# Will this change to a Trainium2 kernel pass its check?

The kernel runs 3 model parts in a row (pe, gru, lumina) on the 8 cores of one Trainium2 chip. It is written with Tile and Bass and kept as a source tree under src/, which a build step joins into one file. The check builds it, runs it in the instruction-level simulator with the race detector on, and compares the outputs with a reference. The source before the change passes.

## The change

~~~diff
--- a/src/gru/section.py
+++ b/src/gru/section.py
@@ -36,8 +36,8 @@
             if step + 1 < c.STEPS:
                 drive.share(nc, a, t, s, step + 1, 1)
                 down_e(nc, a, t, s, e, 7)
-                warm(nc, a, t, 0 if step < 2 else 4)
             recur.turn_state(nc, a, t, k, s, step, "on")
+            warm(nc, a, t, 2 if step < 4 else 0)
         out.last(nc, a, t, s)
         s.dn.wait(nc.sync, 1)
         tk |= l_load.gate_up(nc, t, ins, stream)
--- a/src/pe/attention.py
+++ b/src/pe/attention.py
@@ -6,22 +6,28 @@
 AX = mybir.AxisListType
 BLOCKS = (512, 768, 1024, 0, 256)
 Q, PER = 256, 5
-PAIRS = (0, 4, 6)
+PAIRS = (6, 0, 4)
 AB = ("A", "B")
 FLOOR, UNSAFE = 2.0**-60, 2.0**-58
 def head(h):
     return slice(64 * h, 64 * h + 64)
+def pair_of(n):
+    if n < PER:
+        return (0, 4)[n % 2], n - 2
+    return PAIRS[(n - PER) % 3], n - 3 if n > PER else -1
 def scores(nc, a, t, s, n):
-    b, pair = n // PER, PAIRS[n % 3]
-    s.ex.wait(nc.tensor, n - 2)
+    b, (pair, before) = n // PER, pair_of(n)
+    s.ex.wait(nc.tensor, before + 1)
     if n == 0:
+        s.ro.wait(nc.tensor, 10)
+        s.nq.wait(nc.tensor, 2)
+        s.fr.wait(nc.tensor, 3)
+        s.ht.wait(nc.tensor, 10)
+    if n == 1:
+        s.t1.wait(nc.tensor, 5)
+    if n == PER:
         s.ro.wait(nc.tensor, 12)
         s.nq.wait(nc.tensor, 3)
-        s.ht.wait(nc.tensor, 10)
-        s.fr.wait(nc.tensor, 3)
-    if n == 1:
-        s.t1.wait(nc.tensor, 6)
-    if n == 2:
         s.vv.wait(nc.tensor, 5)
     q = slice(BLOCKS[b], BLOCKS[b] + Q)
     for kt in range(2):
@@ -33,14 +39,15 @@
     s.kb.wait(nc.scalar, 5)
     s.st2.wait(nc.scalar, n + 1)
     s.po.wait(nc.scalar, n - 2)
-    s.ex.up(nc.scalar.activation(t["PT"][:, n % 3, :], a.bank(PAIRS[n % 3], 1024), AF.Exp, bias=t["ksm"][:, 7:8], scale=c.SCALE))
+    s.ex.up(nc.scalar.activation(t["PT"][:, n % 3, :], a.bank(pair_of(n)[0], 1024), AF.Exp, bias=t["ksm"][:, 7:8], scale=c.SCALE))
 def weigh(nc, a, t, s, n):
     b = n // PER
     s.ex.wait(nc.tensor, n + 1)
     if n % PER == 0:
         s.nd.wait(nc.tensor, 2 * b - 2)
-        s.vv.wait(nc.tensor, 5)
         s.nk.wait(nc.tensor, 3)
+        s.nq.wait(nc.tensor, 3 if b else 0)
+    s.vv.wait(nc.tensor, 5 if n == PER - 1 else 4)
     for kt in range(2):
         j = 2 * (n % PER) + kt
         for h in range(2):
@@ -79,11 +86,12 @@
     s.fm.up(v.tensor_reduce(out=t["fm"][0:1, 6:7], in_=row, axis=AX.X, op=ALU.min))
     s.fm.wait(v, 7)
     s.fm.up(v.tensor_scalar(t["flag"][:, :], t["fm"][0:1, 6:7], UNSAFE, None, ALU.is_le))
-def programs(nc, a, t, k, s):
+def programs(nc, a, t, k, s, late):
     steps = PER * len(BLOCKS)
     for n in range(2):
         scores(nc, a, t, s, n)
     for n in range(steps):
+        late(n)
         if n + 2 < steps:
             scores(nc, a, t, s, n + 2)
         exponentials(nc, a, t, s, n)
--- a/src/pe/front.py
+++ b/src/pe/front.py
@@ -4,28 +4,22 @@
 from src.pe import attention, ln_a, load, proj, qkv
 from src.pe import config as c
 PE = """H12 T0 H3 T1 H2 B K0 T2 Q0 V0 T3 V1 x0 y0 c0 c1 c2 T4 c3 c4 c5 T5 K1 Q1 T6 k0 q0 T7 k1 V2 x1 T8 q1 y1 V3 T9
-        K2 V4 k2 Q2 x2 q2 y2"""
-ACT = "T0 W T1 B K0 T2 Q0 D0 V0 T3 V1 D1 c0 c1 c2 T4 y0 c3 c4 c5 T5 K1 Q1 T6 T7 V2 T8 y1 V3 T9 K2 V4 Q2 y2"
+        K2 x2 k2"""
+ACT = "T0 W T1 B K0 T2 Q0 D0 V0 T3 V1 D1 c0 c1 c2 T4 y0 c3 c4 c5 T5 K1 Q1 T6 T7 V2 T8 y1 V3 T9 K2"
 DVE = """S0 G0 S1 N0 G1 A W S2 N1 G2 S3 N2 G3 S4 N3 G4 F0 x0 y0 S5 N4 G5 X0 S6 N5 G6 S7 N6 G7 S8 N7 G8 S9 N8 G9 F1 x1 y1
-         k0 q0 N9 X1 k1 q1 x2 k2 X2 Z y2 q2"""
+         k0 q0 N9 X1 k1 q1 x2 X2 Z k2"""
+LATE = (("V4", "V4", ""), ("Q2", "Q2", "y2"), ("y2 q2", "y2", "q2"))
 UNIT = {"K": lambda g: 2 * g, "Q": lambda g: 2 * g + 1}
 NORM = {"x": "K", "y": "Q"}
 def steps(order):
     for step in order.split():
         yield step[0], int(step[1:] or 0)
 def section(tc, a, t, k, ins, stream):
-    nc = tc.nc
+    nc, tk = tc.nc, {}
     s = Sems(tc, "pf", own="ws fin", pe="bm tr ct pj rt nr pv st2 po fl", act="be ht cd cs qb nq vv ex",
              dve="fr vec st ag hr t1 qc ro sq nk kb cl fm rc nd kl", pool="ve rs wo")
-    done = {}
-    a.used.clear()
-    with tc.tile_critical(name="pe_front", done=done):
-        tk = load.first(nc, t, ins, stream)
-        nc.scalar.preload_act_table_set("natural_log_exp_and_others")
-        tk |= load.second(nc, t, ins, stream, tk)
-        for i in range(c.TILES):
-            ln_a.rstd(nc, t, k, s, i)
-        for op, i in steps(PE):
+    def pe(order):
+        for op, i in steps(order):
             if op == "T":
                 ln_a.transpose(nc, a, t, k, s, i)
             elif op == "B":
@@ -42,7 +36,8 @@
                 qkv.project(nc, a, t, s, UNIT[op](i))
             else:
                 qkv.rotate(nc, a, t, k, s, UNIT[op.upper()](i))
-        for op, i in steps(ACT):
+    def act(order):
+        for op, i in steps(order):
             if op == "D":
                 qkv.duplicate(nc, t, s, stream, tk, i)
             elif op == "W":
@@ -59,7 +54,8 @@
                 qkv.store_norms(nc, a, t, s, 2 * i + 1)
             else:
                 qkv.add_bias(nc, a, t, s, UNIT[op](i))
-        for op, i in steps(DVE):
+    def dve(order):
+        for op, i in steps(order):
             if op == "S":
                 ln_a.stats(nc, t, s, stream, tk, i)
             elif op == "G":
@@ -80,11 +76,25 @@
                 ln_a.scale_weights(nc, t, s, stream, tk, nc.vector, range(3, 8))
             else:
                 qkv.combine(nc, a, t, s, UNIT[op.upper()](i))
-        attention.programs(nc, a, t, k, s)
+    def late(n):
+        for engine, order in zip((pe, act, dve), LATE[n] if n < len(LATE) else ()):
+            engine(order)
+    done = {}
+    a.used.clear()
+    with tc.tile_critical(name="pe_front", done=done):
+        tk.update(load.first(nc, t, ins, stream))
+        nc.scalar.preload_act_table_set("natural_log_exp_and_others")
+        tk.update(load.second(nc, t, ins, stream, tk))
+        for i in range(c.TILES):
+            ln_a.rstd(nc, t, k, s, i)
+        pe(PE)
+        act(ACT)
+        dve(DVE)
+        attention.programs(nc, a, t, k, s, late)
         s.vv.wait(nc.sync, 5)
         s.ro.wait(nc.sync, 12)
         tk["w_down"] = load.down(nc, t, ins, stream, 1)
-        tk |= l_load.modulation(nc, t, ins, stream)
+        tk.update(l_load.modulation(nc, t, ins, stream))
         proj.fold_scale(nc, t, s, stream, tk)
         close(nc, a, s, done, "dve act pe pool")
     return tk
--- a/src/pe/qkv.py
+++ b/src/pe/qkv.py
@@ -3,6 +3,8 @@
 from src.pe import config as c
 AF = mybir.ActivationFunctionType
 ALU = mybir.AluOpType
+def turn_bank(m):
+    return 7 if m == 5 else 4 + m % 2
 def unit(m):
     at, n = c.GROUPS[m // 2]
     return (0 if m % 2 else 1), at, n, ("QA", "QB") if m % 2 else ("KA", "KB")
@@ -53,14 +55,14 @@
     s.qb.wait(nc.tensor, m + 1)
     s.cs.wait(nc.tensor, 6)
     s.t1.wait(nc.tensor, m - 1)
-    s.rt.up(nc.tensor.matmul(a.bank(4 + m % 2, n), lhsT=k.rot, rhs=t["qk0"][:, col, at : at + n], start=True, stop=True))
+    s.rt.up(nc.tensor.matmul(a.bank(turn_bank(m), n), lhsT=k.rot, rhs=t["qk0"][:, col, at : at + n], start=True, stop=True))
 def combine(nc, a, t, s, m):
     col, at, n, names = unit(m)
     cols = slice(at, at + n)
     q, tmp = t["qk0"][:, col, cols], t["rope_tmp"][:, m % 2, 0:n]
     s.cs.wait(nc.vector, 6)
     s.rt.wait(nc.vector, m + 1)
-    s.t1.up(nc.vector.tensor_tensor(out=tmp, in0=a.bank(4 + m % 2, n), in1=t["sinT"][:, cols], op=ALU.mult))
+    s.t1.up(nc.vector.tensor_tensor(out=tmp, in0=a.bank(turn_bank(m), n), in1=t["sinT"][:, cols], op=ALU.mult))
     s.qc.up(nc.vector.tensor_tensor(out=q, in0=q, in1=t["cosT"][:, cols], op=ALU.mult))
     s.qc.wait(nc.vector, m + 1)
     for h, name in enumerate(names):
~~~

## Review

The diff reorders the attention pairs and moves the last projection units (Q2, V4, y2, q2) into the attention loop. The first question, from the hunks of src/pe/attention.py: which banks, tiles and semaphores do scores, exponentials and weigh use?

~~~text
$ cat -n src/pe/attention.py | sed -n '1,80p'
1	from concourse import mybir
2	from src.common import attend
3	from src.pe import config as c
4	AF = mybir.ActivationFunctionType
5	ALU = mybir.AluOpType
6	AX = mybir.AxisListType
7	BLOCKS = (512, 768, 1024, 0, 256)
8	Q, PER = 256, 5
9	PAIRS = (0, 4, 6)
10	AB = ("A", "B")
11	FLOOR, UNSAFE = 2.0**-60, 2.0**-58
12	def head(h):
13	    return slice(64 * h, 64 * h + 64)
14	def scores(nc, a, t, s, n):
15	    b, pair = n // PER, PAIRS[n % 3]
16	    s.ex.wait(nc.tensor, n - 2)
17	    if n == 0:
18	        s.ro.wait(nc.tensor, 12)
19	        s.nq.wait(nc.tensor, 3)
20	        s.ht.wait(nc.tensor, 10)
21	        s.fr.wait(nc.tensor, 3)
22	    if n == 1:
23	        s.t1.wait(nc.tensor, 6)
24	    if n == 2:
25	        s.vv.wait(nc.tensor, 5)
26	    q = slice(BLOCKS[b], BLOCKS[b] + Q)
27	    for kt in range(2):
28	        j = 2 * (n % PER) + kt
29	        for h, x in enumerate(AB):
30	            last = nc.tensor.matmul(a.bank(pair + h, Q, at=Q * kt), lhsT=t["K" + x][:, 128 * j : 128 * j + 128], rhs=t["Q" + x][:, q], start=True, stop=True)
31	    s.st2.up(last)
32	def exponentials(nc, a, t, s, n):
33	    s.kb.wait(nc.scalar, 5)
34	    s.st2.wait(nc.scalar, n + 1)
35	    s.po.wait(nc.scalar, n - 2)
36	    s.ex.up(nc.scalar.activation(t["PT"][:, n % 3, :], a.bank(PAIRS[n % 3], 1024), AF.Exp, bias=t["ksm"][:, 7:8], scale=c.SCALE))
37	def weigh(nc, a, t, s, n):
38	    b = n // PER
39	    s.ex.wait(nc.tensor, n + 1)
40	    if n % PER == 0:
41	        s.nd.wait(nc.tensor, 2 * b - 2)
42	        s.vv.wait(nc.tensor, 5)
43	        s.nk.wait(nc.tensor, 3)
44	    for kt in range(2):
45	        j = 2 * (n % PER) + kt
46	        for h in range(2):
47	            last = nc.tensor.matmul(a.bank(2 + b % 2, Q, at=Q * h), lhsT=t["V"][:, j, 64 * h : 64 * h + 128], rhs=t["PT"][:, n % 3, 512 * h + Q * kt : 512 * h + Q * kt + Q],
48	                                    start=j == 0 and h == 0, stop=j == c.TILES - 1, skip_group_check=True)
49	    s.po.up(last)
50	def slots(t, b, h):
51	    at = BLOCKS[b]
52	    if at < c.FIRST:
53	        return t["send_e"][head(h), at // 64 : at // 64 + 4, :], lambda x: x.rearrange("p (r i) -> p r i", r=4)
54	    step = (at - c.FIRST) // 128
55	    out = t["send_g"][head(h), :, :].rearrange("p r (t i) -> p t r i", t=6)[:, step : step + 2, :, :]
56	    return out, lambda x: x.rearrange("p (t r i) -> p t r i", t=2, r=8)
57	def divide(nc, a, t, s, b):
58	    v, bank = nc.vector, 2 + b % 2
59	    s.po.wait(v, PER * b + PER)
60	    cl, rc = t["cl"][:, b % 2, :], t["rc"][:, b % 2, :]
61	    for h in range(2):
62	        s.cl.up(v.tensor_scalar(cl[head(h)], a.bank(bank, Q, rows=head(1 - h), at=Q * h), FLOOR, None, ALU.max))
63	    s.cl.wait(v, 2 * b + 2)
64	    s.fm.up(v.tensor_reduce(out=t["fm"][:, b : b + 1], in_=cl, axis=AX.X, op=ALU.min))
65	    s.rc.up(v.reciprocal(rc, cl))
66	    s.rc.wait(v, b + 1)
67	    for h in range(2):
68	        out, cut = slots(t, b, h)
69	        s.nd.up(attend.weigh(nc, out, cut(a.bank(bank, Q, rows=head(h), at=Q * h)), cut(rc[head(h)])))
70	def report(nc, a, t, k, s):
71	    v = nc.vector
72	    s.fm.wait(v, 5)
73	    s.fm.up(v.tensor_reduce(out=t["fm"][:, 5:6], in_=t["fm"][:, 0:5], axis=AX.X, op=ALU.min))
74	    s.fm.wait(nc.tensor, 6)
75	    s.ex.wait(nc.tensor, PER * len(BLOCKS))
76	    row = a.bank(0, 128, rows=slice(0, 1))
77	    s.fl.up(nc.tensor.matmul(row, lhsT=t["fm"][:, 5:6], rhs=k.ident32[:, :], start=True, stop=True))
78	    s.fl.wait(v, 1)
79	    s.fm.up(v.tensor_reduce(out=t["fm"][0:1, 6:7], in_=row, axis=AX.X, op=ALU.min))
80	    s.fm.wait(v, 7)
~~~

Those lines showed score banks at PAIRS (0,1), (4,5), (6,7), output banks 2 and 3, and st2, ex, po, nd counts, with programs still beyond line 80. The next question, from the qkv.py hunk: which banks and semaphores do project, rotate, combine and add_bias use, so that unit 5, which the diff moves into the attention loop, can be placed against the score banks?

~~~text
$ cat -n src/pe/qkv.py | sed -n '1,80p'
1	from concourse import mybir
2	from src.common import rope
3	from src.pe import config as c
4	AF = mybir.ActivationFunctionType
5	ALU = mybir.AluOpType
6	def unit(m):
7	    at, n = c.GROUPS[m // 2]
8	    return (0 if m % 2 else 1), at, n, ("QA", "QB") if m % 2 else ("KA", "KB")
9	def frame(nc, t, s, part):
10	    for name, half in ((("QA", 64), ("QB", 0)), (("KA", 64), ("KB", 0)))[part]:
11	        last = nc.vector.memset(t[name][half : half + 64, :], 0.0)
12	    s.fr.up(last)
13	    if part:
14	        s.fr.wait(nc.vector, 2)
15	        for name, row in (("KA", 64), ("KB", 0)):
16	            last = nc.vector.memset(t[name][row : row + 1, :], 1.0)
17	        s.fr.up(last)
18	def duplicate(nc, t, s, stream, tk, j):
19	    for ticket in tk["cs"][3 * j : 3 * j + 3]:
20	        stream.need(nc.scalar, ticket)
21	    for h in range(2):
22	        s.cd.up(rope.duplicate(nc, t["csrow"], t["csdup"], c.TILES, j, h))
23	def block(x):
24	    return x // 3, *((0, 4, 0), (512, 4, 4), (1024, 2, 8))[x % 3]
25	def table_block(nc, a, t, k, s, x):
26	    j, at, w, tile = block(x)
27	    s.cd.wait(nc.tensor, 2 * j + 2)
28	    s.cs.wait(nc.tensor, x - 1)
29	    for n in range(w):
30	        last = rope.transpose(nc, t["csdup"], j, tile + n, w, n, k.ident, a.bank(4 + x % 2, 128 * w))
31	    s.ct.up(last)
32	def store_block(nc, a, t, s, x):
33	    j, at, w, _ = block(x)
34	    s.ct.wait(nc.scalar, x + 1)
35	    s.cs.up(nc.scalar.copy(t[("cosT", "sinT")[j]][:, at : at + 128 * w], a.bank(4 + x % 2, 128 * w)))
36	def project(nc, a, t, s, m):
37	    col, at, n, _ = unit(m)
38	    s.ws.wait(nc.tensor, 8)
39	    s.ht.wait(nc.tensor, (at + n) // 128)
40	    s.nk.wait(nc.tensor, (m - 2) // 2 + 1 if m > 1 and m % 2 == 0 else 0)
41	    s.nq.wait(nc.tensor, (m - 2) // 2 + 1 if m > 1 and m % 2 else 0)
42	    ps = a.bank(2 + m % 2, n)
43	    for ch in range(c.K):
44	        last = nc.tensor.matmul(ps, lhsT=t["wqkv"][:, col, ch, :], rhs=t["hT"][:, ch, at : at + n], start=ch == 0, stop=ch == c.K - 1)
45	    s.pj.up(last)
46	def add_bias(nc, a, t, s, m):
47	    col, at, n, _ = unit(m)
48	    s.be.wait(nc.scalar, 2)
49	    s.pj.wait(nc.scalar, m + 1)
50	    s.qb.up(nc.scalar.activation(t["qk0"][:, col, at : at + n], a.bank(2 + m % 2, n), AF.Identity, bias=t["beff"][:, col : col + 1]))
51	def rotate(nc, a, t, k, s, m):
52	    col, at, n, _ = unit(m)
53	    s.qb.wait(nc.tensor, m + 1)
54	    s.cs.wait(nc.tensor, 6)
55	    s.t1.wait(nc.tensor, m - 1)
56	    s.rt.up(nc.tensor.matmul(a.bank(4 + m % 2, n), lhsT=k.rot, rhs=t["qk0"][:, col, at : at + n], start=True, stop=True))
57	def combine(nc, a, t, s, m):
58	    col, at, n, names = unit(m)
59	    cols = slice(at, at + n)
60	    q, tmp = t["qk0"][:, col, cols], t["rope_tmp"][:, m % 2, 0:n]
61	    s.cs.wait(nc.vector, 6)
62	    s.rt.wait(nc.vector, m + 1)
63	    s.t1.up(nc.vector.tensor_tensor(out=tmp, in0=a.bank(4 + m % 2, n), in1=t["sinT"][:, cols], op=ALU.mult))
64	    s.qc.up(nc.vector.tensor_tensor(out=q, in0=q, in1=t["cosT"][:, cols], op=ALU.mult))
65	    s.qc.wait(nc.vector, m + 1)
66	    for h, name in enumerate(names):
67	        rows = slice(64 * h, 64 * h + 64)
68	        s.ro.up(nc.vector.tensor_tensor(out=t[name][rows, cols], in0=q[rows], in1=tmp[rows], op=ALU.add))
69	MARGIN = 1 + 1 / 64
70	def square(nc, t, s, m):
71	    col, at, n, _ = unit(m)
72	    q = t["qk0"][:, col, at : at + n]
73	    s.qb.wait(nc.vector, m + 1)
74	    s.nr.wait(nc.vector, m - 1)
75	    s.sq.up(nc.vector.tensor_tensor(out=t[f"sq{m % 2}"][:, 0:n], in0=q, in1=q, op=ALU.mult))
76	def norms(nc, a, t, k, s, m):
77	    col, _, n, _ = unit(m)
78	    s.sq.wait(nc.tensor, m + 1)
79	    rhs = t[f"sq{m % 2}"][:, 0:n]
80	    if col:
~~~

Still from the hunks: the order strings in src/pe/front.py dispatch onto engine functions. Which call does each letter make on each engine?

~~~text
$ cat -n src/pe/front.py | sed -n '1,80p'
1	from src.common.sems import Sems, close
2	from src.common.warm import warm
3	from src.lumina import load as l_load
4	from src.pe import attention, ln_a, load, proj, qkv
5	from src.pe import config as c
6	PE = """H12 T0 H3 T1 H2 B K0 T2 Q0 V0 T3 V1 x0 y0 c0 c1 c2 T4 c3 c4 c5 T5 K1 Q1 T6 k0 q0 T7 k1 V2 x1 T8 q1 y1 V3 T9
7	        K2 V4 k2 Q2 x2 q2 y2"""
8	ACT = "T0 W T1 B K0 T2 Q0 D0 V0 T3 V1 D1 c0 c1 c2 T4 y0 c3 c4 c5 T5 K1 Q1 T6 T7 V2 T8 y1 V3 T9 K2 V4 Q2 y2"
9	DVE = """S0 G0 S1 N0 G1 A W S2 N1 G2 S3 N2 G3 S4 N3 G4 F0 x0 y0 S5 N4 G5 X0 S6 N5 G6 S7 N6 G7 S8 N7 G8 S9 N8 G9 F1 x1 y1
10	         k0 q0 N9 X1 k1 q1 x2 k2 X2 Z y2 q2"""
11	UNIT = {"K": lambda g: 2 * g, "Q": lambda g: 2 * g + 1}
12	NORM = {"x": "K", "y": "Q"}
13	def steps(order):
14	    for step in order.split():
15	        yield step[0], int(step[1:] or 0)
16	def section(tc, a, t, k, ins, stream):
17	    nc = tc.nc
18	    s = Sems(tc, "pf", own="ws fin", pe="bm tr ct pj rt nr pv st2 po fl", act="be ht cd cs qb nq vv ex",
19	             dve="fr vec st ag hr t1 qc ro sq nk kb cl fm rc nd kl", pool="ve rs wo")
20	    done = {}
21	    a.used.clear()
22	    with tc.tile_critical(name="pe_front", done=done):
23	        tk = load.first(nc, t, ins, stream)
24	        nc.scalar.preload_act_table_set("natural_log_exp_and_others")
25	        tk |= load.second(nc, t, ins, stream, tk)
26	        for i in range(c.TILES):
27	            ln_a.rstd(nc, t, k, s, i)
28	        for op, i in steps(PE):
29	            if op == "T":
30	                ln_a.transpose(nc, a, t, k, s, i)
31	            elif op == "B":
32	                ln_a.biases(nc, a, t, s, stream, tk)
33	            elif op == "H":
34	                warm(nc, a, t, i, 7)
35	            elif op in "xy":
36	                qkv.norms(nc, a, t, k, s, UNIT[NORM[op]](i))
37	            elif op == "c":
38	                qkv.table_block(nc, a, t, k, s, i)
39	            elif op == "V":
40	                qkv.values(nc, a, t, s, i)
41	            elif op in "KQ":
42	                qkv.project(nc, a, t, s, UNIT[op](i))
43	            else:
44	                qkv.rotate(nc, a, t, k, s, UNIT[op.upper()](i))
45	        for op, i in steps(ACT):
46	            if op == "D":
47	                qkv.duplicate(nc, t, s, stream, tk, i)
48	            elif op == "W":
49	                ln_a.scale_weights(nc, t, s, stream, tk, nc.scalar, range(3))
50	            elif op == "T":
51	                ln_a.evacuate(nc, a, t, s, i)
52	            elif op == "B":
53	                ln_a.store_biases(nc, a, t, s, stream, tk)
54	            elif op == "c":
55	                qkv.store_block(nc, a, t, s, i)
56	            elif op == "V":
57	                qkv.store_values(nc, a, t, s, i)
58	            elif op == "y":
59	                qkv.store_norms(nc, a, t, s, 2 * i + 1)
60	            else:
61	                qkv.add_bias(nc, a, t, s, UNIT[op](i))
62	        for op, i in steps(DVE):
63	            if op == "S":
64	                ln_a.stats(nc, t, s, stream, tk, i)
65	            elif op == "G":
66	                ln_a.aggregate(nc, t, s, i)
67	            elif op == "N":
68	                ln_a.normalize(nc, t, s, i)
69	            elif op in "xy":
70	                qkv.square(nc, t, s, UNIT[NORM[op]](i))
71	            elif op == "X":
72	                qkv.store_norms(nc, a, t, s, 2 * i)
73	            elif op == "F":
74	                qkv.frame(nc, t, s, i)
75	            elif op == "Z":
76	                qkv.key_bound(nc, t, s)
77	            elif op == "A":
78	                ln_a.gain(nc, t, s, stream, tk)
79	            elif op == "W":
80	                ln_a.scale_weights(nc, t, s, stream, tk, nc.vector, range(3, 8))
~~~

Those lines showed unit m projecting into bank 2 + m % 2, rotating in bank 4 + m % 2 and each combine raising t1 once, qc once and ro twice; front.py maps V to values, y to norms and store_norms. From src/pe/qkv.py:80 on: which banks and waits do norms, store_norms, key_bound, values and store_values have?

~~~text
$ cat -n src/pe/qkv.py | sed -n '76,140p'
76	def norms(nc, a, t, k, s, m):
77	    col, _, n, _ = unit(m)
78	    s.sq.wait(nc.tensor, m + 1)
79	    rhs = t[f"sq{m % 2}"][:, 0:n]
80	    if col:
81	        last = nc.tensor.matmul(a.bank(2 + m % 2, n), lhsT=k.head_mean, rhs=rhs, start=True, stop=True)
82	    else:
83	        for h in range(2):
84	            row = slice(64 - 64 * h, 65 - 64 * h)
85	            last = nc.tensor.matmul(a.bank(2 + m % 2, n, rows=row), lhsT=k.head_mean[:, 64 * h : 64 * h + 1], rhs=rhs, start=True, stop=True)
86	    s.nr.up(last)
87	def store_norms(nc, a, t, s, m):
88	    col, at, n, names = unit(m)
89	    if col:
90	        s.nr.wait(nc.vector, m + 1)
91	        s.nk.up(nc.vector.tensor_reduce(out=t["ksm"][:, m // 2 : m // 2 + 1], in_=a.bank(2 + m % 2, n), axis=mybir.AxisListType.X, op=ALU.max))
92	    else:
93	        s.nr.wait(nc.scalar, m + 1)
94	        s.fr.wait(nc.scalar, 1)
95	        for h, name in enumerate(names):
96	            row = slice(64 - 64 * h, 65 - 64 * h)
97	            last = nc.scalar.activation(t[name][row, at : at + n], a.bank(2 + m % 2, n, rows=row), AF.Copy, scale=-c.HEAD / 2 * MARGIN)
98	        s.nq.up(last)
99	def key_bound(nc, t, s):
100	    v, x = nc.vector, t["ksm"]
101	    s.nk.wait(v, 3)
102	    s.kb.up(v.tensor_reduce(out=x[:, 4:5], in_=x[:, 0:3], axis=mybir.AxisListType.X, op=ALU.max))
103	    s.kb.wait(v, 1)
104	    for h in range(2):
105	        s.kb.up(v.tensor_copy(x[64 * h : 64 * h + 64, 5:6], x[64 - 64 * h : 128 - 64 * h, 4:5]))
106	    s.kb.wait(v, 3)
107	    s.kb.up(v.tensor_tensor(out=x[:, 6:7], in0=x[:, 4:5], in1=x[:, 5:6], op=ALU.max))
108	    s.kb.wait(v, 4)
109	    s.kb.up(v.tensor_scalar(x[:, 7:8], x[:, 6:7], -c.SCALE * c.HEAD / 2 * MARGIN, None, ALU.mult))
110	def values(nc, a, t, s, v):
111	    s.ws.wait(nc.tensor, 8)
112	    s.ht.wait(nc.tensor, 2 * v + 2)
113	    s.be.wait(nc.tensor, 3)
114	    s.vv.wait(nc.tensor, v - 1)
115	    for i in range(2):
116	        ps = a.bank(6 + v % 2, 128, at=128 * i)
117	        for ch in range(c.K):
118	            nc.tensor.matmul(ps, lhsT=t["hT"][:, ch, 128 * (2 * v + i) : 128 * (2 * v + i) + 128], rhs=t["wqkv"][:, 2, ch, :], start=ch == 0, stop=False)
119	        last = nc.tensor.matmul(ps, lhsT=t["ones"][0:1, :], rhs=t["bvrow"][:, :], start=False, stop=True)
120	    s.pv.up(last)
121	def store_values(nc, a, t, s, v):
122	    s.pv.wait(nc.scalar, v + 1)
123	    out = t["V"][:, 2 * v : 2 * v + 2, :].rearrange("p n (x d) -> p n x d", x=3)[:, :, 0::2, :]
124	    s.vv.up(nc.scalar.copy(out, a.bank(6 + v % 2, 256).rearrange("p (n x d) -> p n x d", n=2, x=2)))
~~~

Those lines showed norms in bank 2 + m % 2, values in bank 6 + v % 2, and the nk, nq and vv increments of store_norms and store_values. By the diff, n=4 and n=6 both use pair 0, while n=6 waits only ex 4, one short of exponentials(4). From the programs hunk: does the loop after src/pe/attention.py:80 place any PE wait for ex 5 before scores(6)?

~~~text
$ cat -n src/pe/attention.py | sed -n '79,100p'
79	    s.fm.up(v.tensor_reduce(out=t["fm"][0:1, 6:7], in_=row, axis=AX.X, op=ALU.min))
80	    s.fm.wait(v, 7)
81	    s.fm.up(v.tensor_scalar(t["flag"][:, :], t["fm"][0:1, 6:7], UNSAFE, None, ALU.is_le))
82	def programs(nc, a, t, k, s):
83	    steps = PER * len(BLOCKS)
84	    for n in range(2):
85	        scores(nc, a, t, s, n)
86	    for n in range(steps):
87	        if n + 2 < steps:
88	            scores(nc, a, t, s, n + 2)
89	        exponentials(nc, a, t, s, n)
90	        weigh(nc, a, t, s, n)
91	        if n % PER == PER - 1:
92	            divide(nc, a, t, s, n // PER)
93	            if n // PER == 1:
94	                k.late(nc, s)
95	    report(nc, a, t, k, s)
~~~

Lines 86-90 showed scores(n + 2), then exponentials(n), then weigh(n), so scores(6) follows weigh(3) on the tensor engine, which waits for ex 4; ex 5 is first waited for in weigh(4). Hazards named: banks 0 and 1 at n=6, bank 7 for q2, bank 3 for Q2, waiting loops in the late orders. From Sems in front.py: how do wait and up count?

~~~text
$ cat -n src/common/sems.py | sed -n '1,70p'
1	ENGINES = {"pe": "tensor", "act": "scalar", "dve": "vector", "pool": "gpsimd"}
2	class Sem:
3	    def __init__(self, tc, name):
4	        self.sem = tc.alloc_semaphore(name)
5	        self.n = self.base = 0
6	        self.seen = {}
7	    def rebase(self):
8	        self.base = self.n
9	        return self
10	    def count(self):
11	        return self.n - self.base
12	    def up(self, inst, by=1):
13	        inst.then_inc(self.sem, by)
14	        self.n += by
15	        return self.count()
16	    def wait(self, engine, value):
17	        key = str(engine.engine)
18	        value += self.base
19	        if value > self.base and value > self.seen.get(key, 0):
20	            engine.wait_ge(self.sem, value)
21	            self.seen[key] = value
22	class Sems:
23	    banks = {}
24	    def __init__(self, tc, section, own="", **by_engine):
25	        for name in own.split():
26	            setattr(self, name, Sem(tc, f"{section}_{name}"))
27	        for engine, names in by_engine.items():
28	            bank = self.banks.setdefault((id(tc), engine), [])
29	            for i, name in enumerate(names.split()):
30	                if i == len(bank):
31	                    bank.append(Sem(tc, f"{engine}_{i}"))
32	                assert not hasattr(self, name), name
33	                setattr(self, name, bank[i].rebase())
34	def close(nc, a, s, done, engines, early=(), dram=()):
35	    for sem, names in early:
36	        done[(sem.sem, sem.n)] = a.whole(*names)
37	    for e in engines.split():
38	        s.fin.up(getattr(nc, ENGINES[e]).drain(fusable=True))
39	    done[(s.fin.sem, s.fin.n)] = a.touched(*[n for _, names in early for n in names]) + list(dram)
~~~

Those lines showed that wait emits wait_ge only for a value above the base and above what that engine already waited for, so ex 4 before scores(6) is already seen in weigh(3) and adds nothing. The bank question follows from a.bank in attention.py:30 and 36: which file defines bank, and how does it map index, width and offset to PSUM? A file under src/common is expected to hold it; arena.py is likely.

~~~text
$ cat -n src/common/arena.py | sed -n '1,70p'
1	from concourse import mybir
2	BF = mybir.dt.bfloat16
3	F32 = mybir.dt.float32
4	I32 = mybir.dt.int32
5	SIZE = {BF: 2, F32: 4, I32: 4}
6	REGIONS = {"A": (0, 65536), "B": (65536, 65536), "C": (131072, 16384), "D": (147456, 65344)}
7	TOTAL = 212800
8	BANK = 512
9	class Tensors(dict):
10	    def __init__(self, used):
11	        super().__init__()
12	        self.used = used
13	    def __getitem__(self, name):
14	        self.used.add(name)
15	        return super().__getitem__(name)
16	class Arena:
17	    def __init__(self, nc):
18	        self.nc = nc
19	        base = -(-nc.sbuf_base // 32) * 32
20	        self.slab = nc.alloc_sbuf_tensor("arena_slab", [128, TOTAL], mybir.dt.uint8)
21	        self.base = base
22	        self.pairs = [nc.alloc_psum_tensor(f"banks{2 * i}{2 * i + 1}", [128, 2 * BANK], F32) for i in range(4)]
23	        self.used = set()
24	        self.t = Tensors(self.used)
25	    def place(self, plan):
26	        for name, (region, offset, shape, dtype) in plan.items():
27	            start, room = REGIONS[region]
28	            size = SIZE[dtype]
29	            for n in shape[1:]:
30	                size *= n
31	            assert offset % 32 == 0 and offset + size <= room, (name, offset, size, room)
32	            assert name not in self.t, name
33	            self.t[name] = self.nc.alloc_sbuf_tensor_at(name, list(shape), dtype, offset=self.base + start + offset)
34	        return self.t
35	    def bank(self, i, cols=BANK, rows=slice(0, 128), at=0):
36	        start = BANK * (i % 2) + at
37	        assert start + cols <= 2 * BANK
38	        self.used.add(i // 2)
39	        return self.pairs[i // 2][rows, start : start + cols]
40	    def bank_bf(self, i, cols=2 * BANK, rows=slice(0, 128), at=0):
41	        return self.bank(i, cols // 2, rows, at // 2).bitcast(BF)
42	    def whole(self, *names):
43	        out = []
44	        for n in names:
45	            x = self.pairs[n] if isinstance(n, int) else dict.__getitem__(self.t, n)
46	            out.append(x[tuple(slice(None) for _ in x.shape)])
47	        return out
48	    def touched(self, *but):
49	        names = [n for n in self.used if n not in but]
50	        return self.whole(*sorted(names, key=str))
~~~

Lines 35-39 showed bank(pair, 1024) as the whole tensor pairs[pair // 2], so scores(6) and exponentials(4) share banks 0 and 1. The other hunk moves warm in src/gru/section.py: which bank and which count does warm take, and where is it called and defined across src?

~~~text
$ grep -rnE 'warm\(|def late|GROUPS =|def turn_state|hT.*bank|bank_bf\(' src
src/pe/config.py:9:GROUPS = ((0, 256), (256, 512), (768, 512))
src/pe/front.py:34:                warm(nc, a, t, i, 7)
src/pe/attention_true_max.py:23:            ps = a.bank_bf(4 + h, 128, rows=row)
src/pe/ln_m.py:11:    s.vt.up(nc.tensor.transpose(a.bank_bf(3, 48, at=64), t["vrow"][:, :], k.ident[0:48, 0:48]))
src/pe/ln_m.py:14:    s.vec.up(nc.scalar.copy(t["vec"][:, :], a.bank_bf(3, 48, at=64)))
src/pe/ln_m.py:52:            ps = a.bank_bf(4 + ch // 5, 96, at=128 * (ch % 5))
src/pe/ln_m.py:60:            last = nc.tensor.transpose(a.bank_bf(3 - j // 2, 128, at=128 * (j % 2)), h[:, 128 * j : 128 * j + 128], k.ident)
src/pe/ln_m.py:75:            scale(nc, t, s, eng, ch, t["h2T"][:, ch, 0:96], a.bank_bf(4 + ch // 5, 96, at=128 * (ch % 5)))
src/pe/ln_m.py:80:                scale(nc, t, s, eng, 4 * f + j, t["h2T"][:, 4 * f + j, 96:160], a.bank_bf(3 - j // 2, 64, at=128 * (j % 2) + 64 * f))
src/pe/ln_a.py:58:    ps, h = a.bank_bf(i % 2), t[f"hrow{i % 3}"]
src/pe/ln_a.py:64:    ps = a.bank_bf(i % 2).rearrange("p (c r) -> p c r", c=c.K)
src/gru/drive.py:12:        last = nc.tensor.transpose(a.bank_bf(5, 96, at=96 * q), t["y_g"][:, 128 * q : 128 * q + 128], k.ident[0:96, 0:96])
src/gru/drive.py:16:    s.xt.up(nc.vector.tensor_copy(t["gxT"][:, :, :].rearrange("p q i -> p (q i)"), a.bank_bf(5, 576)))
src/gru/recur.py:47:def turn_state(nc, a, t, k, s, step, which):
src/gru/recur.py:59:        s.hm.up(nc.vector.tensor_copy(t["ghT"][:, n, 0:4, :], cut(a.bank(3, 128))))
src/gru/section.py:39:                warm(nc, a, t, 0 if step < 2 else 4)
src/gru/section.py:80:        warm(nc, a, t, 18)
src/common/warm.py:1:def warm(nc, a, t, n, bank=7, times=4):
src/common/arena.py:40:    def bank_bf(self, i, cols=2 * BANK, rows=slice(0, 128), at=0):
src/common/consts.py:38:    def late(self, nc, s):
src/lumina/sections.py:23:        warm(nc, a, t, 18)
src/lumina/sections.py:63:        warm(nc, a, t, 20)
src/lumina/sections.py:78:        warm(nc, a, t, 10)
src/lumina/mod.py:9:    s.ct.up(nc.tensor.transpose(a.bank_bf(6, 12), t["lvrow"][:, :], k.ident[0:12, 0:12]))
src/lumina/mod.py:20:    s.cs.up(nc.scalar.activation(t["condb"][:, :], a.bank_bf(6, 12), AF.Silu))
src/lumina/fold.py:8:    s.gt.up(nc.tensor.transpose(a.bank_bf(3, 4, at=160)[:, 0:3], t["lgrow"][:, :], k.ident[0:3, 0:3]))
src/lumina/fold.py:22:    nc.vector.tensor_copy(t["lgv"][:, 0:3], a.bank_bf(3, 4, at=160)[:, 0:3])
src/lumina/ln.py:36:        last = nc.tensor.transpose(a.bank_bf(bank, w, at=w * j), h[0:w, 128 * j : 128 * j + 128], k.ident[0:w, 0:w])
src/lumina/ln.py:40:    src = a.bank_bf(bank, 96 * groups).rearrange("p (j g i) -> p j g i", j=3, g=groups)
src/lumina/attention.py:25:            last = nc.tensor.transpose(a.bank_bf(6, 128, rows=slice(p, p + 1), at=256 * slot + 128 * u), t["lnmx"][:, u, h : h + 1], k.ident)
src/lumina/attention.py:29:    nc.vector.tensor_copy(t["lnmT"][0:1, :, :].rearrange("p n q -> p (n q)"), a.bank_bf(6, 512, rows=slice(0, 1)))
src/lumina/attention.py:30:    s.mt.up(nc.vector.tensor_copy(t["lnmT"][64:65, 0, :], a.bank_bf(6, 256, rows=slice(64, 65))))
~~~

Those lines showed GROUPS = ((0, 256), (256, 512), (768, 512)), so block 0 at 512 is in unit Q1 and block 1 at 768 in Q2, and warm(nc, a, t, n, bank=7, times=4) by default. From src/gru/section.py:39: what stands before and after the moved warm?

~~~text
$ cat -n src/gru/section.py | sed -n '1,60p'
1	from src.common.sems import Sems, close
2	from src.common.warm import warm
3	from src.gru import config as c
4	from src.gru import drive, load, out, recur
5	from src.lumina import ln
6	from src.lumina import load as l_load
7	from src.pe import mlp
8	def section(tc, a, t, k, ins, stream, tk, every):
9	    nc = tc.nc
10	    s = Sems(tc, "g", own="ho fin", pe="yt pb pt pr pz pn pe pl dn fm ht", act="r z n hl da", dve="xt dv h t1 t2 zh om on hm yp yl ye fy y st fi fo hr",
11	             pool="kp rs rv rp")
12	    done = {}
13	    a.used.clear()
14	    with tc.tile_critical(name="gru", done=done):
15	        tk["gxl"] = load.last_rows(nc, t, stream)
16	        e = iter(range(mlp.M))
17	        down_e(nc, a, t, s, e, 8)
18	        drive.first_state(nc, a, t, k, s, stream, tk)
19	        for half in range(2):
20	            drive.transpose_rows(nc, a, t, k, s, half)
21	        down_e(nc, a, t, s, e, 4)
22	        for b in range(6):
23	            drive.all_rows(nc, a, t, s, stream, tk, b)
24	        down_e(nc, a, t, s, e, 6)
25	        for gate in (0, 2, 1):
26	            drive.share(nc, a, t, s, 0, gate)
27	        for step in range(c.STEPS):
28	            for gate in (0, 2, 1):
29	                recur.state_share(nc, a, t, s, stream, tk, step, gate)
30	            if step + 1 < c.STEPS:
31	                drive.share(nc, a, t, s, step + 1, 0)
32	                drive.share(nc, a, t, s, step + 1, 2)
33	            else:
34	                out.early(nc, a, t, s, stream, tk)
35	            recur.turn_state(nc, a, t, k, s, step, "zh")
36	            if step + 1 < c.STEPS:
37	                drive.share(nc, a, t, s, step + 1, 1)
38	                down_e(nc, a, t, s, e, 7)
39	                warm(nc, a, t, 0 if step < 2 else 4)
40	            recur.turn_state(nc, a, t, k, s, step, "on")
41	        out.last(nc, a, t, s)
42	        s.dn.wait(nc.sync, 1)
43	        tk |= l_load.gate_up(nc, t, ins, stream)
44	        s.dn.wait(nc.sync, 2)
45	        tk |= l_load.w_o(nc, t, ins, stream)
46	        tk |= l_load.rows(nc, t, every, stream)
47	        recur.store_rest(nc, a, t, s, 0)
48	        for b in (1, 3, 5):
49	            drive.store_all(nc, a, t, s, b)
50	        for step in range(c.STEPS):
51	            recur.gates(nc, a, t, s, step)
52	            recur.store_rest(nc, a, t, s, step + 1)
53	        for ticket in tk["gh0"]:
54	            stream.need(nc.vector, ticket)
55	        s.h.up(nc.vector.tensor_copy(t["gh"][:, :], t["gh0"][:, :]))
56	        recur.store_main(nc, a, t, s, 0)
57	        drive.store_rows(nc, a, t, s)
58	        for b in (0, 2, 4):
59	            drive.store_all(nc, a, t, s, b)
60	        for step in range(c.STEPS):
~~~

Those lines showed down_e(nc, a, t, s, e, 7), where 7 sits where 8, 4 and 6 sit elsewhere, likely a count of units, and warm issued after it before the change. The open question from section.py:39: which PSUM banks do the files below src/gru name, and does one of them name bank 7, the default bank of warm?

~~~text
$ grep -rnE 'bank\(|bank =|BANK|banks|def down_e|mlp\.' src/gru
src/gru/drive.py:3:BLOCK, BANKS = 384, (0, 1, 2, 3, 4, 7)
src/gru/drive.py:28:    out = a.bank(BANKS[b], BLOCK, rows=slice(0, 96))
src/gru/drive.py:36:    src, out = a.bank(BANKS[b], BLOCK, rows=slice(0, 96)), driven(t, BLOCK * b, BLOCK)
src/gru/drive.py:49:        pe.matmul(a.bank(gate, c.W, rows(g)), lhsT=t["gsel"][:, step, :], rhs=driven(t, c.D * gate + c.W * g, c.W), start=True, stop=gate == 2, skip_group_check=True)
src/gru/drive.py:56:    nc.tensor.matmul(a.bank(3, 128), lhsT=part[:, 0:128], rhs=k.ident, start=start, stop=stop, skip_group_check=True)
src/gru/drive.py:58:        last = nc.tensor.matmul(a.bank(4, 128, rows=slice(64 * half, 64 * half + 64)), lhsT=part[:, 128:192], rhs=k.ident, start=start, stop=stop, skip_group_check=True)
src/gru/recur.py:17:            out = a.bank(gate, c.W, rows(g), at=c.W if gate == 2 else 0)
src/gru/recur.py:24:    s.r.up(nc.scalar.activation(t["gr"][:, :], a.bank(R, c.W), AF.Sigmoid))
src/gru/recur.py:27:    s.z.up(nc.scalar.activation(t["gz"][:, :], a.bank(Z, c.W), AF.Sigmoid))
src/gru/recur.py:36:    s.t1.up(v.tensor_tensor(out=t["gt"][:, :], in0=a.bank(N, c.W, at=c.W), in1=t["gr"][:, :], op=ALU.mult))
src/gru/recur.py:38:    s.t2.up(v.tensor_tensor(out=t["gt"][:, :], in0=a.bank(N, c.W), in1=t["gt"][:, :], op=ALU.add))
src/gru/recur.py:59:        s.hm.up(nc.vector.tensor_copy(t["ghT"][:, n, 0:4, :], cut(a.bank(3, 128))))
src/gru/recur.py:64:        s.hm.up(nc.vector.tensor_copy(t["glast"][:, 0:4, 16:32], cut(a.bank(3, 128))[:, :, 0:16]))
src/gru/recur.py:69:        src = cut(a.bank(4, 128, rows=p))[:, half::2, :]
src/gru/section.py:16:        e = iter(range(mlp.M))
src/gru/section.py:65:                mlp.finish(nc, a, t, s, "e")
src/gru/section.py:82:def down_e(nc, a, t, s, steps, n):
src/gru/section.py:84:        last = mlp.down_e(nc, a, t, i)
src/gru/section.py:85:        if i in (mlp.LATE - 1, mlp.M - 1):
src/gru/out.py:12:            last = nc.tensor.matmul(a.bank(bank, w, rows=slice(0, 64)), lhsT=t["gtr"][:, q, :], rhs=t["gw_o"][:, q, at : at + w], start=q == 0, stop=q == c.K - 1)
src/gru/out.py:22:            last = nc.tensor.matmul(a.bank(6, c.OUT_W, rows=slice(32 * g, 32 * g + 32)), lhsT=t["glast"][:, q, :], rhs=t["gw_o"][:, q, at : at + c.OUT_W], start=q == 0, stop=q == c.K - 1, skip_group_check=True)
src/gru/out.py:36:        s.yp.up(nc.vector.tensor_tensor(out=t["gyp"][:, at : at + w], in0=a.bank(bank, w, rows=slice(0, 64)), in1=t["gyp"][:, at : at + w], op=ALU.add))
src/gru/out.py:40:    s.yl.up(nc.vector.tensor_tensor(out=t["gyl"][:, :], in0=a.bank(6, c.OUT_W), in1=t["gxl"][:, :], op=ALU.add))
~~~

Those lines showed bank 7 in drive.BANKS[5], read again at drive.py:36; out.py:12 takes its bank from a variable not shown. The question from drive.py:28-49: does share at step 0 make the tensor engine wait for the copy out of bank 7, so that warm at steps 0 and 1, absent before the change, follows that read?

~~~text
$ cat -n src/gru/drive.py | sed -n '20,58p'
20	        s.xt.wait(pe, 1)
21	        for ticket in tk["gb"] + tk["w_in"]:
22	            stream.need(pe, ticket)
23	    if b in (3, 4):
24	        s.hm.wait(pe, 1)
25	        s.hl.wait(pe, 2)
26	    at = BLOCK * b
27	    bias = t["gb_rz"][:, at : at + BLOCK] if b < 4 else t["gb_n"][:, at - 1536 : at - 1536 + BLOCK]
28	    out = a.bank(BANKS[b], BLOCK, rows=slice(0, 96))
29	    pe.matmul(out, lhsT=t["ones"][0:1, 0:96], rhs=bias, start=True, stop=False)
30	    for q in range(c.K):
31	        last = pe.matmul(out, lhsT=t["gxT"][:, q, :], rhs=t["w_in"][:, q, at : at + BLOCK], start=False, stop=q == c.K - 1)
32	    s.pb.up(last)
33	def driven(t, at, w):
34	    return t["gdrz"][:, at : at + w] if at < 1536 else t["gdn"][:, at - 1536 : at - 1536 + w]
35	def store_all(nc, a, t, s, b):
36	    src, out = a.bank(BANKS[b], BLOCK, rows=slice(0, 96)), driven(t, BLOCK * b, BLOCK)
37	    if b % 2:
38	        s.pb.wait(nc.scalar, b + 1)
39	        s.da.up(nc.scalar.copy(out, src))
40	    else:
41	        s.pb.wait(nc.vector, b + 1)
42	        s.dv.up(nc.vector.tensor_copy(out, src))
43	def share(nc, a, t, s, step, gate):
44	    pe = nc.tensor
45	    (s.r, s.z, s.t2)[gate].wait(pe, step)
46	    s.dv.wait(pe, gate + 1)
47	    s.da.wait(pe, gate + 1)
48	    for g in range(c.FOLD):
49	        pe.matmul(a.bank(gate, c.W, rows(g)), lhsT=t["gsel"][:, step, :], rhs=driven(t, c.D * gate + c.W * g, c.W), start=True, stop=gate == 2, skip_group_check=True)
50	def first_state(nc, a, t, k, s, stream, tk):
51	    for ticket in tk["gh0"]:
52	        stream.need(nc.tensor, ticket)
53	    s.h.wait(nc.tensor, 1)
54	    s.pt.up(turn(nc, a, t["gh0"], k, True, True))
55	def turn(nc, a, part, k, start, stop):
56	    nc.tensor.matmul(a.bank(3, 128), lhsT=part[:, 0:128], rhs=k.ident, start=start, stop=stop, skip_group_check=True)
57	    for half in range(2):
58	        last = nc.tensor.matmul(a.bank(4, 128, rows=slice(64 * half, 64 * half + 64)), lhsT=part[:, 128:192], rhs=k.ident, start=start, stop=stop, skip_group_check=True)
~~~

Lines 43-49 showed share waiting da gate + 1, so share(0, 2) waits for da 3, the third copy, which section.py:48-49 issues for b = 5; warm at steps 0 and 1 therefore follows the read of bank 7. The last question from section.py:39: which SBUF tile and bank columns does warm touch, and does it raise a semaphore?

~~~text
$ cat -n src/common/warm.py | sed -n '1,20p'
1	def warm(nc, a, t, n, bank=7, times=4):
2	    ones = t["ones"][:, :].unsqueeze(1).broadcast_to([128, times, 128])
3	    for _ in range(n):
4	        nc.tensor.matmul(a.bank(bank, 128 * times).rearrange("p (n c) -> p n c", n=times), lhsT=t["ones"][:, :], rhs=ones, start=True, stop=True)
~~~

Lines 1-4 showed that warm multiplies the tile ones into one bank and raises no semaphore; the bank of out.py:12 was not seen. The pair order fires on the lines read: scores(6) overwrites banks 0 and 1 with ex 4 seen while exponentials(4) raises ex 5. The question for the check: does the detector report this overlap between the tensor and scalar engines?

## Verdict

1. The change gives n = 0 to 6 the pairs 0, 4, 0, 4, 0, 6, 0 and moves V4, Q2, y2 and q2 into iterations 0 to 2.
2. Before, PAIRS[n % 3] reused a pair after three steps, and ex n - 2 covered exponentials(n - 3).
3. Now pair_of(6) returns pair 0 with before = 3, so scores(6) waits for ex 4. Pair 0 was last used at n = 4, whose exponentials raises ex 5. attention.py:86-90 puts scores(6) after weigh(3), which waits for ex 4, and before weigh(4), the first wait for ex 5. sems.py:19 drops the repeated wait. arena.py:35-39 makes exponentials(4) read banks 0 and 1, which scores(6) writes. Nothing orders them: this fires.
4. q2 in bank 7: weigh(0) waits for vv 4, so V3 has left it; scores(5) waits for ro 12 before pair 6. V4 in bank 6 is stored by vv 5. Closed.
5. Bank 3: Q2 waits for nq 2 (qkv.py:41), weigh(5) for nq 3. GROUPS puts block 0 in Q1, and scores(5) waits for ro 12 before block 1. Closed.
6. Cycles: V4 precedes exponentials(0) on the scalar engine, Q2 precedes exponentials(1), y2 precedes exponentials(2); each wait looks to earlier work. None found.
7. GRU warm in bank 7: share(0, 2) waits for da 3. The bank at out.py:12 stays open, of low weight.

Forecast: data race.

## The check

~~~text
tile_stack_pe_gru_lumina.py: 47 modules, 2103 lines
E   concourse.bass_interp.WorkerRaceCondition: Worker process crashed during simulation: 1 (exit code 1), 2 (exit code 1), 3 (exit code 1), 4 (exit code 1), 5 (exit code 1), 6 (exit code 1), 7 (exit code 1), 8 (exit code 1)
E   Worker 1 raised bass_rust.PsumBankConflict: PSUM bank conflict (core 0): PE WRITE(banks01) and the earlier Activation READ(banks01) both use PSUM bank 0, partitions 0-31, and nothing orders them: the earlier instruction is Activation instruction #48 and engine PE is only synchronized with Activation instructions through #47. Two engines may not access one 2048-byte PSUM bank within the same 32-partition quadrant at the same time, reads included and whether or not their bytes overlap (here partitions 0-127 on Activation and 0-127 on PE): the bank is one single-ported RAM per partition and the hardware does not arbitrate. On trn2 the NEFF runs to completion and NRT reports TRAINIUM_NC_ERROR_TYPE_PSUM_COLLISION (NRT_EXEC_COMPLETED_WITH_ERR, code 1004), a colliding read can return corrupted data and a colliding Activation or DVE write is mostly dropped; measured for every pairing of a PE write, an Activation read or write and a DVE read or write in one block, clean across quadrants and across banks. Order the two with a semaphore wait, or put them on different banks. (neuron-cc's sch
E   Prior Instruction I-1063 : ACT Activation wait:S[pe_8]>=2 out=[dt.bfloat16@timed_kernel/PT_146_set+1024:[[3072, 128], [1, 1024]]] in=[dt.float32@banks01_set:[[1024, 128], [1, 1024]], dt.float32@timed_kernel/ksm_130_set+7:[[8, 128], [1, 1]], 0.125, 0] func=ActivationFunctionType.Exp  update:S[act_7]++1 layer=timed_kernel
E   Current Instruction I-1057 :  PE Matmult out=[dt.float32@banks01_set:[[1024, 128], [1, 256]]] in=[dt.bfloat16@timed_kernel/QA_136_set+768:[[1280, 128], [1, 256]], dt.bfloat16@timed_kernel/KA_138_set+256:[[1280, 128], [1, 128]]] start_tensor_calc=True stop_tensor_calc=True tile_size=(128, 128) tile_position=(0, 0)  layer=timed_kernel
E   Prior READ AP: PhysicalAccessPattern(ap=[[1024, 128], [1, 1024]], offset=0, dtype=dt.float32, dynamic_ap_info=None, memref='banks01', memsetref='banks01_set', shape_register=None, bass_ap=None)
E   Current WRITE AP: PhysicalAccessPattern(ap=[[1024, 128], [1, 256]], offset=0, dtype=dt.float32, dynamic_ap_info=None, memref='banks01', memsetref='banks01_set', shape_register=None, bass_ap=None)
E   Prior Instruction Traceback:
E     File "test_sim_stack_pe_gru_lumina.py", line 1161, in test_tile_stack_pe_gru_lumina
E       _rtest()
E     File "test_sim_stack_pe_gru_lumina.py", line 867, in test_tile_stack_pe_gru_lumina
E       _ret = tile_stack_pe_gru_lumina_kernel(tc, ins, outs)
E     File "src/main.py:8, in tile_stack_pe_gru_lumina_kernel
E       schedule__run(tc, ins, outs)
E     File "src/schedule.py:35, in schedule__run
E       tk = common_exchange__scatter(tc, [(t["recv_g"][:, :, :], t["send_g"][:, :, :]), (t["recv_e"][:, :, :], t["send_e"][:, :, :])], body=before_mix)
E     File "src/common/exchange.py:6, in common_exchange__scatter
E       made = body()
E     File "src/schedule.py:30, in before_mix
E       tk = pe_front__section(tc, a, t, k, ins, stream)
E     File "src/pe/front.py:93, in pe_front__section
E       pe_attention__programs(nc, a, t, k, s, late)
E     File "src/pe/attention.py:97, in pe_attention__programs
E       pe_attention__exponentials(nc, a, t, s, n)
E     File "src/pe/attention.py:42, in pe_attention__exponentials
E       s.ex.up(nc.scalar.activation(t["PT"][:, n % 3, :], a.bank(pe_attention__pair_of(n)[0], 1024), pe_attention__AF.Exp, bias=t["ksm"][:, 7:8], scale=pe_config__SCALE))
E   Current Instruction Traceback:
E     File "test_sim_stack_pe_gru_lumina.py", line 1161, in test_tile_stack_pe_gru_lumina
E       _rtest()
E     File "test_sim_stack_pe_gru_lumina.py", line 867, in test_tile_stack_pe_gru_lumina
E       _ret = tile_stack_pe_gru_lumina_kernel(tc, ins, outs)
E     File "src/main.py:8, in tile_stack_pe_gru_lumina_kernel
E       schedule__run(tc, ins, outs)
E     File "src/schedule.py:35, in schedule__run
E       tk = common_exchange__scatter(tc, [(t["recv_g"][:, :, :], t["send_g"][:, :, :]), (t["recv_e"][:, :, :], t["send_e"][:, :, :])], body=before_mix)
E     File "src/common/exchange.py:6, in common_exchange__scatter
E       made = body()
E     File "src/schedule.py:30, in before_mix
E       tk = pe_front__section(tc, a, t, k, ins, stream)
E     File "src/pe/front.py:93, in pe_front__section
E       pe_attention__programs(nc, a, t, k, s, late)
...
E       pe_attention__scores(nc, a, t, s, n + 2)
E     File "src/pe/attention.py:36, in pe_attention__scores
E       last = nc.tensor.matmul(a.bank(pair + h, pe_attention__Q, at=pe_attention__Q * kt), lhsT=t["K" + x][:, 128 * j : 128 * j + 128], rhs=t["Q" + x][:, q], start=True, stop=True)
E   (The other workers' errors are in this exception's `raised`, and on stderr.)
1 failed
~~~

## Finding the cause

The check reports a bank conflict in banks01: the scores write with QA offset 768 and KA offset 256, which is block 1 with j = 2, hence n = 6, against an earlier exponentials read. From the traceback through attention.py: how does pair_of stand in the changed file, and does another line rely on the order inside PAIRS?

~~~text
$ cat -n src/pe/attention.py | sed -n '7,58p'
7	BLOCKS = (512, 768, 1024, 0, 256)
8	Q, PER = 256, 5
9	PAIRS = (6, 0, 4)
10	AB = ("A", "B")
11	FLOOR, UNSAFE = 2.0**-60, 2.0**-58
12	def head(h):
13	    return slice(64 * h, 64 * h + 64)
14	def pair_of(n):
15	    if n < PER:
16	        return (0, 4)[n % 2], n - 2
17	    return PAIRS[(n - PER) % 3], n - 3 if n > PER else -1
18	def scores(nc, a, t, s, n):
19	    b, (pair, before) = n // PER, pair_of(n)
20	    s.ex.wait(nc.tensor, before + 1)
21	    if n == 0:
22	        s.ro.wait(nc.tensor, 10)
23	        s.nq.wait(nc.tensor, 2)
24	        s.fr.wait(nc.tensor, 3)
25	        s.ht.wait(nc.tensor, 10)
26	    if n == 1:
27	        s.t1.wait(nc.tensor, 5)
28	    if n == PER:
29	        s.ro.wait(nc.tensor, 12)
30	        s.nq.wait(nc.tensor, 3)
31	        s.vv.wait(nc.tensor, 5)
32	    q = slice(BLOCKS[b], BLOCKS[b] + Q)
33	    for kt in range(2):
34	        j = 2 * (n % PER) + kt
35	        for h, x in enumerate(AB):
36	            last = nc.tensor.matmul(a.bank(pair + h, Q, at=Q * kt), lhsT=t["K" + x][:, 128 * j : 128 * j + 128], rhs=t["Q" + x][:, q], start=True, stop=True)
37	    s.st2.up(last)
38	def exponentials(nc, a, t, s, n):
39	    s.kb.wait(nc.scalar, 5)
40	    s.st2.wait(nc.scalar, n + 1)
41	    s.po.wait(nc.scalar, n - 2)
42	    s.ex.up(nc.scalar.activation(t["PT"][:, n % 3, :], a.bank(pair_of(n)[0], 1024), AF.Exp, bias=t["ksm"][:, 7:8], scale=c.SCALE))
43	def weigh(nc, a, t, s, n):
44	    b = n // PER
45	    s.ex.wait(nc.tensor, n + 1)
46	    if n % PER == 0:
47	        s.nd.wait(nc.tensor, 2 * b - 2)
48	        s.nk.wait(nc.tensor, 3)
49	        s.nq.wait(nc.tensor, 3 if b else 0)
50	    s.vv.wait(nc.tensor, 5 if n == PER - 1 else 4)
51	    for kt in range(2):
52	        j = 2 * (n % PER) + kt
53	        for h in range(2):
54	            last = nc.tensor.matmul(a.bank(2 + b % 2, Q, at=Q * h), lhsT=t["V"][:, j, 64 * h : 64 * h + 128], rhs=t["PT"][:, n % 3, 512 * h + Q * kt : 512 * h + Q * kt + Q],
55	                                    start=j == 0 and h == 0, stop=j == c.TILES - 1, skip_group_check=True)
56	    s.po.up(last)
57	def slots(t, b, h):
58	    at = BLOCKS[b]
~~~

In the same file programs calls k.late(nc, s) after the divide of block 1. The question is whether another file of src reads PAIRS or pair_of, so that exchanging 0 and 4 in PAIRS could disturb it.

~~~text
$ grep -rnE 'PAIRS|pair_of' src
src/pe/attention_true_max.py:4:from src.pe.attention import AB, BLOCKS, PAIRS, PER, Q, head, slots
src/pe/attention_true_max.py:29:        pair = PAIRS[n % 3]
src/pe/attention.py:9:PAIRS = (6, 0, 4)
src/pe/attention.py:14:def pair_of(n):
src/pe/attention.py:17:    return PAIRS[(n - PER) % 3], n - 3 if n > PER else -1
src/pe/attention.py:19:    b, (pair, before) = n // PER, pair_of(n)
src/pe/attention.py:42:    s.ex.up(nc.scalar.activation(t["PT"][:, n % 3, :], a.bank(pair_of(n)[0], 1024), AF.Exp, bias=t["ksm"][:, 7:8], scale=c.SCALE))
~~~

Lines 14-17 confirmed pair 0 at n = 4 and n = 6 with before = 3, and the grep showed that src/pe/attention_true_max.py:4 and 29 also take PAIRS. From those two lines: which other banks does that file name by number, and does its order suit (6, 0, 4) as in the changed file or (6, 4, 0)?

~~~text
$ cat -n src/pe/attention_true_max.py | sed -n '1,80p'
1	from concourse import mybir
2	from src.common import attend
3	from src.pe import config as c
4	from src.pe.attention import AB, BLOCKS, PAIRS, PER, Q, head, slots
5	AF = mybir.ActivationFunctionType
6	CHUNKS = ((0, 512), (512, 512), (1024, 256))
7	def again(tc, a, t, k):
8	    with tc.If(tc.nc.values_load(t["flag"][0:1, 0:1], min_val=0, max_val=1) != 0, preferred_fallthrough_block=False):
9	        for b in range(len(BLOCKS)):
10	            maxima(tc.nc, a, t, k, b)
11	            block(tc.nc, a, t, b)
12	def maxima(nc, a, t, k, b):
13	    for i in range(2):
14	        at = BLOCKS[b] + 128 * i
15	        for h, x in enumerate(AB):
16	            for j, (key, w) in enumerate(CHUNKS):
17	                ps = a.bank(h, w)
18	                nc.tensor.matmul(ps, lhsT=t["Q" + x][head(h), at : at + 128], rhs=t["K" + x][head(h), key : key + w], start=True, stop=True)
19	                attend.maxima(nc, ps, t["fmx"][:, h, j : j + 1])
20	        attend.negate(nc, t["fmx"][:, :, :], t["nmx"][:, i, :])
21	        for h, x in enumerate(AB):
22	            row = slice(64 - 64 * h, 65 - 64 * h)
23	            ps = a.bank_bf(4 + h, 128, rows=row)
24	            nc.tensor.transpose(ps, t["nmx"][:, i, h : h + 1], k.ident)
25	            nc.vector.tensor_copy(t["Q" + x][row, at : at + 128], ps)
26	def block(nc, a, t, b):
27	    q, bank = slice(BLOCKS[b], BLOCKS[b] + Q), 2 + b % 2
28	    for n in range(PER):
29	        pair = PAIRS[n % 3]
30	        for kt in range(2):
31	            j = 2 * n + kt
32	            for h, x in enumerate(AB):
33	                nc.tensor.matmul(a.bank(pair + h, Q, at=Q * kt), lhsT=t["K" + x][:, 128 * j : 128 * j + 128], rhs=t["Q" + x][:, q], start=True, stop=True)
34	        p = t["PT"][:, n % 3, :]
35	        nc.scalar.activation(p, a.bank(pair, 1024), AF.Exp, scale=c.SCALE)
36	        for kt in range(2):
37	            j = 2 * n + kt
38	            for h in range(2):
39	                nc.tensor.matmul(a.bank(bank, Q, at=Q * h), lhsT=t["V"][:, j, 64 * h : 64 * h + 128], rhs=p[:, 512 * h + Q * kt : 512 * h + Q * kt + Q],
40	                                 start=j == 0 and h == 0, stop=j == c.TILES - 1, skip_group_check=True)
41	    for h in range(2):
42	        rc = t["rc"][head(h), 0, :]
43	        nc.vector.reciprocal(rc, a.bank(bank, Q, rows=head(1 - h), at=Q * h))
44	        out, cut = slots(t, b, h)
45	        attend.weigh(nc, out, cut(a.bank(bank, Q, rows=head(h), at=Q * h)), cut(rc))
~~~

Lines 26-40 of attention_true_max.py take pair as PAIRS[n % 3] for both the scores write and its read, with bank 2 + b % 2 besides; lines 17 and 23 use bank h and bank 4 + h. No waits are written in that file, so Tile likely orders these accesses. The question is whether exchanging 0 and 4 in PAIRS removes the conflict at n = 6 without disturbing another step.

The message names a tensor engine write and an earlier scalar engine read in banks01, the latter instruction 48 while the former is ordered only through 47. The write has QA offset 768 and KA offset 256, so it is scores(6); the read is exponentials(4), which takes the pair of n = 4. The change set PAIRS = (6, 0, 4) at attention.py:9, and pair_of in lines 14-17 gives pair 0 at n = 4 and again at n = 6, but returns before = 3 for n = 6. scores(6) thus waits for ex 4, already seen in weigh(3). exponentials(4) raises ex 5, which the tensor engine first awaits in weigh(4), after scores(6). With PAIRS = (6, 4, 0), n = 6 takes pair 4, last used at n = 3, and n = 7 takes pair 0, last used at n = 4, so n - 3 is right for both.

~~~diff
--- a/src/pe/attention.py
+++ b/src/pe/attention.py
@@ -6,7 +6,7 @@
 AX = mybir.AxisListType
 BLOCKS = (512, 768, 1024, 0, 256)
 Q, PER = 256, 5
-PAIRS = (6, 0, 4)
+PAIRS = (6, 4, 0)
 AB = ("A", "B")
 FLOOR, UNSAFE = 2.0**-60, 2.0**-58
 def head(h):
~~~

The check likely passes: each score step from n = 6 on then waits for the exponentials of the last step on its own pair, and the number of waits and the overlap meant by the change stay as they are. The least certain part is the later code whose PSUM banks were not read.

~~~text
tile_stack_pe_gru_lumina.py: 47 modules, 2103 lines
Relative error of output 0 in the simulator: 3.132e-03
Relative error of output 1 in the simulator: 4.552e-03
Relative error of output 2 in the simulator: 4.995e-03
1 passed
~~~

## Why

In src/pe/attention.py the change gave n = 4 and n = 6 the same pair 0 (tensor banks01), while pair_of(6) returned before = 3. scores(6) therefore asked for ex 4, already awaited in weigh(3); exponentials(4), which reads these banks, raises ex 5, which the tensor engine first awaits in weigh(4), after scores(6). The check stopped with a PsumBankConflict: PE was synchronized through Activation instruction 47, and the read was 48. Replacing PAIRS = (6, 0, 4) with (6, 4, 0), the sole edit, put n = 6 on pair 4, last used at n = 3, and the check passed.

Before the change and in the passing version, each scores step reusing a pair follows a tensor-engine wait for the ex count of the exponentials that last read it; in the failing version, scores(6) followed a wait for one less.

Read before the verdict: src/pe/attention.py:1-80, src/pe/qkv.py:1-80, src/pe/front.py:1-80, src/pe/qkv.py:76-140, src/pe/attention.py:79-100, src/common/sems.py:1-70, src/common/arena.py:1-70, src/gru/section.py:1-60, src/gru/drive.py:20-58, src/common/warm.py:1-20.
